# Will this change to a Trainium2 kernel pass its check?

The kernel runs 3 model parts in a row (tinyllama, hgrn, minicpm2) on the 8 cores of one Trainium2 chip. It is written with Tile and Bass and kept as a source tree under src/, which a build step joins into one file. The check builds it, runs it in the instruction-level simulator with the race detector on, and compares the outputs with a reference. The source before the change passes.

## The change

~~~diff
--- a/src/common/exchange.py
+++ b/src/common/exchange.py
@@ -68,12 +68,12 @@
         for arm in cx.tc.SwitchCoreId([mybir.EngineType.Pool], n=ARMS):
             rank = arm.logical % 8
             peer = _route(arm, rank, 0)
-            for (dst, slot, src), slots in zip(parts, arrived):
-                for to, what in zip(slot(rank), src):
-                    cc.remote_dma(to, what, remote_sem=slots, pid=peer.peer_pid, routing_id=peer.peer_routing_id, dma_engine_mask=peer.peer_dma_mask)
+            for (_, slot, src, senders), slots in zip(parts, arrived):
+                if rank < senders:
+                    cc.remote_dma(slot(rank), src, remote_sem=slots, pid=peer.peer_pid, routing_id=peer.peer_routing_id, dma_engine_mask=peer.peer_dma_mask)
             if rank == 0:
-                for (dst, slot, src), slots in zip(parts, arrived):
-                    engines = len(src) * sum(bin(_route(arm, r, 0).peer_dma_mask).count("1") for r in range(8))
+                for (dst, _, _, senders), slots in zip(parts, arrived):
+                    engines = sum(bin(_route(arm, r, 0).peer_dma_mask).count("1") for r in range(senders))
                     cc.wait_inc(slots, engines, acquire=[dst])
         self._sent(name)
 def _route(arm, sender, receiver):
--- a/src/minicpm2/finish.py
+++ b/src/minicpm2/finish.py
@@ -4,16 +4,9 @@
 def run(cx):
     nc, x = cx.nc, cx["x4_all"]
     recv, landing = cx["recv3"], cx["landing"]
-    groups = [slice(32 * i, 32 * i + SEQS) for i in range(4)]
-    last = (recv[:], lambda r: [recv[rows, r] for rows in groups], [cx["part3"][rows] for rows in groups])
-    before = (landing[:], lambda r: [landing[:, r]], [cx["y1_own"][:].rearrange("p g c -> p (g c)")])
-    cx.exchange.send_to_rank0("y2", [last, before])
+    before = cx["y1_own"][:].rearrange("p g c -> p (g c)")
+    cx.exchange.send_to_rank0("y2", [(recv[:], lambda r: recv[:, r], cx["part3"][:], 8), (landing[:], lambda r: landing[:, r], before, OWNERS)])
     yield
-    out = cx.outs[1].rearrange("(g p) (r c) -> g p r c", p=128, r=OWNERS)
-    for arm in cx.tc.SwitchCoreId([mybir.EngineType.SP], n=128):
-        if arm.logical % 8 == 0:
-            for g in range(3):
-                nc.sync.dma_start(out=out[g], in_=landing[:, :OWNERS, g * 256 : g * 256 + 256])
     ps = cx.bank([128, 384], F32, (1,))
     def add(r):
         nc.tensor.matmul(ps[:], lhsT=cx["ident"][:], rhs=recv[:, r, :], start=r == 0, stop=r == 7)
@@ -27,6 +20,11 @@
     y = cx.tile("y2", [128, 384], BF16)
     nc.vector.tensor_copy(y[:], ps[:])
     for i in range(4):
-        nc.sync.dma_start(out=cx.outs[2][:, i * 384 : i * 384 + 384], in_=y[32 * i : 32 * i + SEQS, :])
+        nc.scalar.dma_start(out=cx.outs[2][:, i * 384 : i * 384 + 384], in_=y[32 * i : 32 * i + SEQS, :])
+    out = cx.outs[1].rearrange("(g p) (r c) -> g p r c", p=128, r=OWNERS)
+    for arm in cx.tc.SwitchCoreId([mybir.EngineType.SP], n=128):
+        if arm.logical % 8 == 0:
+            for g in range(3):
+                nc.sync.dma_start(out=out[g], in_=landing[:, :OWNERS, g * 256 : g * 256 + 256])
     yield
 
--- a/src/minicpm2/mix.py
+++ b/src/minicpm2/mix.py
@@ -15,8 +15,7 @@
     nc.vector.tensor_copy(pT[:], ps[:])
     nc.scalar.copy(p_new[:SEQS], new[:])
     yield
-    out = cx.bank([128, 6, 64], F32, (6,))
-    nc.vector.memset(out[:], 0.0)
+    out = cx["mixed3"]
     for q in range(6):
         for k in range(BLOCKS + 1):
             for i in range(4):
--- a/src/minicpm2/mlp.py
+++ b/src/minicpm2/mlp.py
@@ -4,6 +4,8 @@
 from src.minicpm2.qkv import gained
 def up(cx):
     nc = cx.nc
+    out = cx.live["down3"] = cx.bank([128, 384], F32, (0,))
+    nc.vector.memset(out[:], 0.0)
     h, scale = gained(cx, cx["x4_all"], "minicpm2_g_m", "h4")
     gate, lift = (cx.bank([SEQS, HIDDEN], F32, (n,)) for n in (4, 5))
     for k in range(KT):
@@ -13,15 +15,14 @@
     side, hid = cx.tile("side3", [SEQS, HIDDEN], BF16), cx.tile("hid3", [SEQS, HIDDEN], BF16)
     nc.scalar.activation(out=side[:], in_=gate[:], func=ACT.Silu, scale=scale[:])
     nc.vector.scalar_tensor_tensor(out=hid[:], in0=lift[:], scalar=scale[:], in1=side[:], op0=ALU.mult, op1=ALU.mult)
+    yield
     ps = cx.bank([120, 4, SEQS], BF16, (6,))
     for k in range(4):
         transpose.to_bank(cx, ps[:, k, :], [(0, hid[:, k * 120 : k * 120 + 120])])
     nc.vector.tensor_copy(cx.tile("hidT3", [120, 4, SEQS], BF16)[:], ps[:])
     yield
 def down(cx):
-    nc, hid = cx.nc, cx["hidT3"]
-    ps = cx.bank([128, 384], F32, (0,))
-    nc.vector.memset(ps[:], 0.0)
+    nc, hid, ps = cx.nc, cx["hidT3"], cx["down3"]
     for i in range(4):
         for k in range(4):
             nc.tensor.matmul(ps[32 * i : 32 * i + SEQS, :], lhsT=hid[:, k, :], rhs=cx.stream.ktile("wd3", k)[:, i * 384 : i * 384 + 384], start=k == 0, stop=k == 3)
--- a/src/minicpm2/plan.py
+++ b/src/minicpm2/plan.py
@@ -31,7 +31,7 @@
     Load("wq3", "gatesB", "qkv3", by_ktiles(KT, 320, 4, lambda ins: [(at, ins["minicpm2_w_" + x]) for at, x in ((0, "q"), (192, "k"), (256, "v"))])),
     Load("v_past", "tail", "mix", _past("minicpm2_v_past")),
     Load("wp3", "tail", "proj3", rows_192("minicpm2_w_o_own")),
-    Load("wgu3", "qkv3", "up3", by_ktiles(KT, 960, 1, lambda ins: [(0, ins["minicpm2_w_gate"]), (480, ins["minicpm2_w_up"])])),
+    Load("wgu3", "scores", "up3", by_ktiles(KT, 960, 1, lambda ins: [(0, ins["minicpm2_w_gate"]), (480, ins["minicpm2_w_up"])])),
     Load("wd3", "mix", "up3", [([120, 4, 1536], _down)]),
 ]
 EXCHANGES = {
--- a/src/minicpm2/scores.py
+++ b/src/minicpm2/scores.py
@@ -3,6 +3,8 @@
 from src.minicpm2.config import PAIRS, ROWS
 def run(cx):
     nc, kT, qz = cx.nc, cx["kT3"], cx["qz"]
+    mixed = cx.live["mixed3"] = cx.bank([128, 6, 64], F32, (6,))
+    nc.vector.memset(mixed[:], 0.0)
     ps = cx.bank([ROWS, 1024], F32, (2,))
     for lo, hi in ((0, 512), (512, 641)):
         for j in range(PAIRS):
--- a/src/schedule.py
+++ b/src/schedule.py
@@ -124,20 +124,21 @@
     some(few, 1)
     some(turning, 2)
     go(few)
+    go(turning, finish2.reduce(cx, TAIL, TAIL, 6))
     some(scale, 1)
-    up, stored = mlp2.up(cx, B, (3, 4), scale), finish1.store(cx, C, (0, 1))
-    some(turning, 2)
-    some(stored, 2)
+    up = mlp2.up(cx, B, (3, 4), scale)
     some(up, 2)
-    go(finish2.reduce(cx, TAIL, TAIL, 6), turning, stored)
+    go(finish1.store(cx, C, (0, 1)))
     return up
 def minicpm2(cx, b):
     asking, scored, mixed = qkv3.run(cx), scores.run(cx), mix.run(cx)
     cx.stream.hold(some(asking, 1))
+    d = project2.run(cx, BODY, C, 6)
+    some(d, 2)
+    go(asking)
     cx.stream.feed("wgu3")
-    go(project2.run(cx, BODY, C, 6), asking)
     some(scored, 1)
-    go(b, scored)
+    go(d, b, scored)
     cx.stream.feed("wd3")
     go(mlp2.down(cx, B, (4, 5, 7)), mixed)
     scale = mlp2.row(cx, BODY)
@@ -145,14 +146,9 @@
     go(mlp2.up(cx, BODY, (2, 3), scale))
     go(project3.run(cx), mlp2.down(cx, BODY, (4, 5, 6)), mlp2.down(cx, A, (4, 5, 6)))
     raised = mlp3.up(cx)
-    some(raised, 12)
-    go(finish2.reduce(cx, B, B, 2))
-    finish2.turn(cx, B, 3)
-    go(raised, mlp3.down(cx), finish2.reduce(cx, BODY, BODY, 2), finish2.reduce(cx, A, A, 1))
-    finish2.turn(cx, C, 3)
-    finish2.turn(cx, A, 4)
-    last = finish3.run(cx)
-    some(last, 1)
-    matmul.keep_warm(cx, 10240, 5)
-    go(last)
+    some(raised, 13)
+    go(finish2.reduce(cx, B, B, 2), raised, mlp3.down(cx), finish2.reduce(cx, BODY, BODY, 2), finish2.reduce(cx, A, A, 1))
+    for chunk, bank in ((B, 3), (C, 4), (A, 5)):
+        finish2.turn(cx, chunk, bank)
+    go(finish3.run(cx))
 
--- a/src/tinyllama/plan.py
+++ b/src/tinyllama/plan.py
@@ -12,8 +12,8 @@
     ("xg1_allA", 4096, "in", "upA"), ("xg1_allB", 4096, "in", "upB"), ("xg1_allC", 4096, "in", "upC"),
     ("row2", 512, "upA", "upC", 3), ("hid1A", 1536, "upA", "downA"), ("hid1B", 1536, "upB", "downB"), ("hid1C", 1536, "upC", "downB"),
     ("part1", 4096, "downA", "gatesB", 2), ("recv1A", 4096, "upA", "upC"), ("recv1B", 4096, "upA", "gatesA"), ("recv1C", 4096, "upA", "gatesA"),
-    ("y0", 512, "upC", "qkv3", 3), ("y0_rows", 4096, "gatesA", "tail", 2),
-    ("y0_allA", 4096, "upA", "gatesA"), ("y0_allB", 4096, "upA", "proj2"), ("y0_allC", 4096, "upA", "tail"),
+    ("y0", 512, "upC", "qkv3", 3), ("y0_rows", 4096, "gatesA", "qkv3", 2),
+    ("y0_allA", 4096, "upA", "gatesA"), ("y0_allB", 4096, "upA", "proj2"), ("y0_allC", 4096, "upA", "qkv3"),
 ]
 def _p_major(name, chunk):
     def piece(k):
~~~

## Review

The change touches the exchange, the minicpm2 stages, the schedule and tinyllama's plan. Which files make up src/ and which of them hold the code for memory, streams and banks?

~~~text
$ wc -l src/*
    1 src/NAME
  206 src/build.py
   33 src/common/arena.py
    6 src/common/chunks.py
   48 src/common/consts.py
   28 src/common/ctx.py
   80 src/common/exchange.py
   20 src/common/glu.py
   13 src/common/matmul.py
   58 src/common/norm.py
   26 src/common/pipeline.py
   26 src/common/residual.py
   22 src/common/softmax.py
   65 src/common/stream.py
   14 src/common/timeline.py
    6 src/common/transpose.py
   38 src/common/vectors.py
    9 src/common/weave.py
   13 src/hgrn/config.py
   23 src/hgrn/finish.py
   41 src/hgrn/gates.py
   63 src/hgrn/mlp.py
   50 src/hgrn/plan.py
   20 src/hgrn/project.py
   19 src/hgrn/scan.py
    8 src/main.py
   14 src/minicpm2/cache.py
   16 src/minicpm2/config.py
   31 src/minicpm2/finish.py
   39 src/minicpm2/mix.py
   29 src/minicpm2/mlp.py
   41 src/minicpm2/plan.py
   21 src/minicpm2/project.py
   57 src/minicpm2/qkv.py
   12 src/minicpm2/scores.py
  157 src/schedule.py
  122 src/tinyllama/attention.py
   14 src/tinyllama/config.py
   26 src/tinyllama/finish.py
   48 src/tinyllama/inputs.py
   61 src/tinyllama/mlp.py
   65 src/tinyllama/plan.py
   25 src/tinyllama/project.py
   34 src/tinyllama/qkv.py
 1748 total
~~~

The listing gave 44 files, and memory, streams and banks most likely sit in src/common/arena.py, src/common/stream.py and src/common/ctx.py. How does src/common/arena.py place tiles, and what decides when one may reuse the bytes of another?

~~~text
$ cat -n src/common/arena.py | sed -n '1,33p'
1	import random
2	from src.common.timeline import STAGE
3	LIMIT = 207 * 1024
4	ALIGN = 32
5	TRIES = 4000
6	def solve(buffers):
7	    rows = []
8	    for name, size, first, last, *slots in buffers:
9	        step, slots = -(-size // ALIGN) * ALIGN, slots[0] if slots else 1
10	        rows.append((step * slots, name, STAGE[first], STAGE[last], step, slots))
11	    assert len({r[1] for r in rows}) == len(rows), "two buffers share a name"
12	    tops = []
13	    for seed in range(TRIES):
14	        shuffle = random.Random(seed)
15	        weight = {r[1]: r[0] * (r[3] - r[2] + 2) * shuffle.uniform(0.4, 1.0) for r in rows}
16	        places, top = _place(sorted(rows, key=lambda r: (-weight[r[1]], r[1])))
17	        if top <= LIMIT:
18	            return places
19	        tops.append(top)
20	    raise AssertionError(f"no room: {min(tops)}; needed by stage {_needed(rows)}")
21	def _place(rows):
22	    placed, places = [], {}
23	    for total, name, first, last, step, slots in rows:
24	        at = 0
25	        for low, high in sorted((o, o + t) for o, t, f, l in placed if f <= last and first <= l):
26	            if at + total <= low:
27	                break
28	            at = max(at, high)
29	        placed.append((at, total, first, last))
30	        places[name] = (at, step, slots)
31	    return places, max(o + t for o, t, _, _ in placed)
32	def _needed(rows):
33	    return {stage: sum(r[0] for r in rows if r[2] <= n <= r[3]) for stage, n in STAGE.items()}
~~~

Arena places rows so that two overlap in bytes only if their STAGE intervals do not meet, with a random search under 207 * 1024. How does src/common/ctx.py turn these places into tiles?

~~~text
$ cat -n src/common/ctx.py | sed -n '1,28p'
1	from concourse import mybir
2	BF16, F32, I32 = mybir.dt.bfloat16, mybir.dt.float32, mybir.dt.int32
3	ALU, ACT = mybir.AluOpType, mybir.ActivationFunctionType
4	BANK = 2048
5	class Ctx:
6	    def __init__(self, tc, ins, outs, sbuf, psum, places):
7	        self.tc, self.nc, self.ins, self.outs = tc, tc.nc, ins, outs
8	        self.sbuf, self.psum, self.places = sbuf, psum, places
9	        self.live, self.turns = {}, {}
10	        self.pid = self.nc.sync.partition_id()
11	    def tile(self, name, shape, dtype, chunk=""):
12	        place = name + chunk if name + chunk in self.places else name
13	        offset, step, slots = self.places[place]
14	        turn = self.turns.get(place, 0)
15	        self.turns[place] = turn + 1
16	        size = 2 if dtype == BF16 else 4
17	        for n in shape[1:]:
18	            size *= n
19	        assert size <= step, f"{name}: {size} bytes in a buffer of {step}"
20	        t = self.sbuf.tile(list(shape), dtype, offset=offset + (turn % slots) * step, name=f"{name}{turn}")
21	        self.live[name + chunk] = t
22	        return t
23	    def __getitem__(self, name):
24	        return self.live[name]
25	    def bank(self, shape, dtype, ring):
26	        turn = self.turns.get(ring, 0)
27	        self.turns[ring] = turn + 1
28	        return self.psum.tile(list(shape), dtype, offset=ring[turn % len(ring)] * BANK, name=f"bank{ring[turn % len(ring)]}")
~~~

Which stage numbers does src/common/timeline.py give to the names scores, qkv3, tail, proj3 and up3?

~~~text
$ cat -n src/common/timeline.py | sed -n '1,14p'
1	NAMES = (
2	    "in", "attn",
3	    "proj",
4	    "upA", "upB", "downA", "upC",
5	    "downB",
6	    "gatesA",
7	    "gatesB",
8	    "proj2",
9	    "tail",
10	    "qkv3", "scores", "mix", "proj3",
11	    "up3", "fin3",
12	)
13	STAGE = {name: n for n, name in enumerate(NAMES)}
14	FIRST, LAST = NAMES[0], NAMES[-1]
~~~

In src/common/exchange.py before the change, who increments the arrival semaphores of send_to_rank0, and who waits?

~~~text
$ cat -n src/common/exchange.py | sed -n '1,80p'
1	from concourse import mybir
2	from concourse.replica_groups import get_cc_xor_peer_info
3	from src.common.ctx import F32
4	GROUPS = [list(range(8))]
5	ARMS = 256
6	FROM_ALL = "recv3"
7	SLOTS = 64
8	LOOSE = 6
9	ROWS = "R p f -> S p R f"
10	class Exchange:
11	    def __init__(self, cx, groups):
12	        self.cx, self.groups, self.at, self.todo, self.unread = cx, groups, -1, [], {}
13	        self._open_next()
14	    def _open_next(self):
15	        self.at += 1
16	        if self.at == len(self.groups):
17	            return
18	        cx, group = self.cx, self.groups[self.at]
19	        self.todo = [name for name, _ in group]
20	        self._settle()
21	        landing = [self._landing(*tile) for _, tiles in group for tile in tiles]
22	        slots = SLOTS if self.at == 0 else 2 * len(group)
23	        self.opening = cx.tc.collective(replica_groups=GROUPS, shared_outs=landing, sems=slots, stream=f"group{self.at % 2}")
24	        self.cc = self.opening.__enter__()
25	        self.free = list(self.cc.sems)
26	    def _landing(self, buffer, chunk, shape, dtype):
27	        tile = self.cx.tile(buffer, shape, dtype, chunk)
28	        if buffer == FROM_ALL:
29	            self.cx.nc.gpsimd.memset(tile[:], 0.0)
30	        return tile[:]
31	    def _sent(self, name):
32	        assert self.todo.pop(0) == name, name
33	        if not self.todo:
34	            self.opening.__exit__(None, None, None)
35	            self._open_next()
36	    def _settle(self, loose=LOOSE):
37	        self.free_sources(*list(self.unread)[: max(len(self.unread) - loose, 0)])
38	    def free_sources(self, *names):
39	        for name in names:
40	            if name in self.unread:
41	                cc, slot, count, sources = self.unread.pop(name)
42	                cc.wait_inc(slot, count, acquire_for_writing=sources, block_collective=True)
43	    def finish(self):
44	        self._settle(0)
45	    def hold(self, instruction):
46	        cx = self.cx
47	        gate = cx.nc.gpsimd.memset(cx.tile("tiny", [1, 1], F32)[:], 0.0)
48	        how = mybir.DependencyInfo(mybir.DependencyClass.Sync, mybir.DependencyReason.DATA)
49	        cx.tc.add_manual_dep(gate.ins, instruction.ins.name, how, reason="one exchange after the other")
50	    def send(self, name, parts, form="repeat"):
51	        assert self.todo[0] == name, (self.todo, name)
52	        self._settle()
53	        cc, arrived, read = self.cc, self.free.pop(), self.free.pop()
54	        total = 0
55	        for dst, src, pattern in parts:
56	            total += cc.remote_dma_broadcast_einops(dst, src, remote_sem=arrived, local_sem=read, **{form: pattern})
57	        cc.wait_inc(arrived, total, acquire=[dst for dst, _, _ in parts])
58	        count = len(parts) * self.cx.nc.gpsimd.remote_dma_broadcast_local_sem_inc
59	        self.unread[name] = (cc, read, count, [src for _, src, _ in parts])
60	        self._sent(name)
61	    def send_192(self, name, full, half, sent_full, sent_half):
62	        self.send(name, [(full, sent_full, ROWS), (half[0:64, 1:9], sent_half, ROWS), (half[64:128, 0:8], sent_half, ROWS)])
63	    def send_words(self, name, dst, src):
64	        self.send(name, [(dst[:].bitcast(F32), src[:].bitcast(F32), ROWS)])
65	    def send_to_rank0(self, name, parts):
66	        assert self.todo[0] == name, (self.todo, name)
67	        cx, cc, arrived = self.cx, self.cc, [self.free.pop() for _ in parts]
68	        for arm in cx.tc.SwitchCoreId([mybir.EngineType.Pool], n=ARMS):
69	            rank = arm.logical % 8
70	            peer = _route(arm, rank, 0)
71	            for (dst, slot, src), slots in zip(parts, arrived):
72	                for to, what in zip(slot(rank), src):
73	                    cc.remote_dma(to, what, remote_sem=slots, pid=peer.peer_pid, routing_id=peer.peer_routing_id, dma_engine_mask=peer.peer_dma_mask)
74	            if rank == 0:
75	                for (dst, slot, src), slots in zip(parts, arrived):
76	                    engines = len(src) * sum(bin(_route(arm, r, 0).peer_dma_mask).count("1") for r in range(8))
77	                    cc.wait_inc(slots, engines, acquire=[dst])
78	        self._sent(name)
79	def _route(arm, sender, receiver):
80	    return get_cc_xor_peer_info(arm.logical - arm.logical % 8 + sender, sender ^ receiver, node_id_4=arm.node_id_4)
~~~

Stage numbers feed the arena alone in the printed lines: tail 11, qkv3 12, scores 13. Hazards so far: bank 6 (mixed3), bank 0 (down3), bytes of y0_rows and wgu3, arrival counts of y2. Which banks does project2.run take, and after which yields?

~~~text
$ cat -n src/hgrn/project.py | sed -n '1,20p'
1	from src.common import matmul, residual
2	from src.common.chunks import within
3	from src.common.ctx import F32
4	from src.tinyllama.project import kept
5	def run(cx, chunk, whole, bank):
6	    nc, n = cx.nc, chunk.n
7	    y = cx["y0" + whole.name][:, :, within(chunk, whole)]
8	    ps = cx.bank([128, 2, n], F32, (bank,))
9	    nc.tensor.matmul(ps[:], lhsT=cx["ident"][:], rhs=y, start=True, stop=False)
10	    for m in range(2):
11	        nc.tensor.matmul(ps[:, m], lhsT=cx.stream.arrived["bias_o"][0][:, m * 128 : m * 128 + 128], rhs=cx["ones_row"][:, :n], start=False, stop=False)
12	    targets = [(ps[:, m], lambda k, m=m: cx.stream.ktile("wp2", k)[:, m * 128 : m * 128 + 128]) for m in range(2)]
13	    last = matmul.accumulate(cx, targets, ktiles(cx["z_full" + chunk.name], cx["z_half" + chunk.name]), first=False)
14	    yield last
15	    residual.gather(cx, chunk, kept(cx, chunk, ps, "hgrn_g_m", "xg2", "xn2"), "xg2")
16	    yield
17	    residual.send_sums(cx, chunk, "xg2")
18	    yield
19	def ktiles(full, half):
20	    return [(k, full[:, k, :]) for k in range(8)] + [(8 + j, half[:, 2 * j + 1, :]) for j in range(4)]
~~~

project2.run likely reads its bank in its second step, before scores takes bank 6. Where do the yields of src/minicpm2/mlp.py lie, and does down write all 128 partitions of part3?

~~~text
$ cat -n src/minicpm2/mlp.py | sed -n '1,29p'
1	from src.common import transpose
2	from src.common.ctx import ACT, ALU, BF16, F32
3	from src.minicpm2.config import DEPTH, HIDDEN, KT, SEQS
4	from src.minicpm2.qkv import gained
5	def up(cx):
6	    nc = cx.nc
7	    h, scale = gained(cx, cx["x4_all"], "minicpm2_g_m", "h4")
8	    gate, lift = (cx.bank([SEQS, HIDDEN], F32, (n,)) for n in (4, 5))
9	    for k in range(KT):
10	        for ps, at in ((gate, 0), (lift, HIDDEN)):
11	            last = nc.tensor.matmul(ps[:], lhsT=h[:, k // 2, k % 2, :], rhs=cx.stream.ktile("wgu3", k)[:, at : at + HIDDEN], start=k == 0, stop=k == KT - 1)
12	        yield last
13	    side, hid = cx.tile("side3", [SEQS, HIDDEN], BF16), cx.tile("hid3", [SEQS, HIDDEN], BF16)
14	    nc.scalar.activation(out=side[:], in_=gate[:], func=ACT.Silu, scale=scale[:])
15	    nc.vector.scalar_tensor_tensor(out=hid[:], in0=lift[:], scalar=scale[:], in1=side[:], op0=ALU.mult, op1=ALU.mult)
16	    ps = cx.bank([120, 4, SEQS], BF16, (6,))
17	    for k in range(4):
18	        transpose.to_bank(cx, ps[:, k, :], [(0, hid[:, k * 120 : k * 120 + 120])])
19	    nc.vector.tensor_copy(cx.tile("hidT3", [120, 4, SEQS], BF16)[:], ps[:])
20	    yield
21	def down(cx):
22	    nc, hid = cx.nc, cx["hidT3"]
23	    ps = cx.bank([128, 384], F32, (0,))
24	    nc.vector.memset(ps[:], 0.0)
25	    for i in range(4):
26	        for k in range(4):
27	            nc.tensor.matmul(ps[32 * i : 32 * i + SEQS, :], lhsT=hid[:, k, :], rhs=cx.stream.ktile("wd3", k)[:, i * 384 : i * 384 + 384], start=k == 0, stop=k == 3)
28	    nc.scalar.mul(cx.tile("part3", [128, 384], BF16)[:], ps[:], DEPTH)
29	    yield
~~~

New hazard: the change puts finish2.reduce for B and BODY, both with bank 2, in one go. How do go and some in src/common/weave.py interleave the steps of several stages?

~~~text
$ cat -n src/common/weave.py | sed -n '1,9p'
1	def run(*stages):
2	    for stage in stages:
3	        for _ in stage:
4	            pass
5	def some(stage, units):
6	    out = None
7	    for _ in range(units):
8	        out = next(stage, None)
9	    return out
~~~

weave.run finishes each stage before the next, so the two reduces in bank 2 do not mix. In src/common/residual.py, which banks do gather, send_sums and the reduction take, and do they yield while a bank is still unread?

~~~text
$ cat -n src/common/residual.py | sed -n '1,26p'
1	from src.common import vectors
2	from src.common.ctx import ALU, BF16, F32
3	from src.common.exchange import ROWS
4	def reduce_received(cx, received, residual, out, ring):
5	    nc, n = cx.nc, received.shape[2]
6	    ps = cx.bank([128, n], F32, ring)
7	    for r in range(8):
8	        nc.tensor.matmul(ps[:], lhsT=cx["ident"][:], rhs=received[:, r, :], start=r == 0, stop=r == 7)
9	    nc.vector.tensor_tensor(out=out, in0=ps[:].rearrange("p (m t) -> p m t", m=2), in1=residual, op=ALU.add)
10	def with_gain(cx, chunk, x, gain, name):
11	    n = chunk.n
12	    sent = cx.tile(name, [128, 2, n], BF16)
13	    g = vectors.columns(cx, gain, 2).unsqueeze(2).to_broadcast([128, 2, n])
14	    cx.nc.vector.tensor_tensor(out=sent[:], in0=x, in1=g, op=ALU.mult)
15	    return sent
16	def gather(cx, chunk, sent, name):
17	    every = cx[name + "_all" + chunk.name]
18	    cx.exchange.send(name + chunk.name, [(every[:], sent[:].rearrange("p m t -> p (m t)"), ROWS)])
19	def send_sums(cx, chunk, name):
20	    nc, n, sq = cx.nc, chunk.n, cx["sq" + name + chunk.name]
21	    ps = cx.bank([1, n], F32, (7,))
22	    for m in range(2):
23	        nc.tensor.matmul(ps[:], lhsT=cx["ones"][:], rhs=sq[:, m, :], start=m == 0, stop=m == 1)
24	    sums = cx.tile("sums", [1, n], F32)
25	    nc.vector.tensor_copy(sums[:], ps[:])
26	    cx.exchange.send(f"{name} sums {chunk.name}", [(cx["sums_all" + name + chunk.name][:], sums[:], "R p f -> S (R p) f")])
~~~

Which intervals do sums_all, sq and other shared buffers have in src/common/consts.py?

~~~text
$ cat -n src/common/consts.py | sed -n '1,48p'
1	from src.common.ctx import ALU, BF16, F32
2	from src.common.timeline import FIRST, LAST
3	MASKED = -(2.0**100)
4	BUFFERS = [
5	    ("ident", 256, FIRST, LAST),
6	    ("ident32", 512, FIRST, LAST),
7	    ("ones32", 512, FIRST, LAST),
8	    ("ones", 2, FIRST, LAST),
9	    ("power", 4, FIRST, LAST),
10	    ("warm", 1024, FIRST, LAST),
11	    ("turn", 256, FIRST, "attn"),
12	    ("dup", 512, FIRST, "attn"),
13	    ("mask", 256, FIRST, "attn"),
14	    ("vec", 44 * 4, FIRST, LAST),
15	    ("tiny", 32, FIRST, LAST, 40),
16	    ("sums", 512, "proj", "proj3", 4),
17	    ("sums_all", 512, FIRST, "proj3", 10),
18	    ("pre", 2048, "upA", "proj3", 2),
19	    ("side", 512, "upA", "proj3", 2),
20	    ("lift", 256, "upA", "proj3", 2),
21	    ("sq", 512, "proj", "qkv3", 3),
22	]
23	def _diagonal(nc, t, value, base, columns):
24	    nc.gpsimd.affine_select(out=t, in_=t, compare_op=ALU.not_equal, fill=value, base=base, pattern=[[-1, columns]], channel_multiplier=1)
25	def identity(cx, name, dtype):
26	    t = cx.tile(name, [128, 128], dtype)
27	    cx.nc.gpsimd.memset(t[:], 0.0)
28	    _diagonal(cx.nc, t[:], 1.0, 0, 128)
29	def warm(cx):
30	    cx.nc.vector.memset(cx.tile("warm", [128, 512], BF16)[:], 0.0)
31	def build(cx):
32	    nc = cx.nc
33	    nc.vector.memset(cx.tile("ones32", [128, 128], F32)[:], 1.0)
34	    nc.vector.memset(cx.tile("ones", [128, 1], BF16)[:], 1.0)
35	    nc.vector.memset(cx.tile("power", [128, 1], F32)[:], -0.5)
36	    t = cx.tile("turn", [128, 128], BF16)
37	    nc.gpsimd.memset(t[:], 0.0)
38	    for block in range(4):
39	        up = block % 2 == 0
40	        _diagonal(nc, t[:, block * 32 : block * 32 + 32], -1.0 if up else 1.0, -32 * block + (-32 if up else 32), 32)
41	    dup = cx.tile("dup", [128, 2, 128], BF16)
42	    for i, name in enumerate(("ident", "turn")):
43	        src = cx[name][:, 0:64].unsqueeze(1).to_broadcast([128, 2, 64])
44	        nc.gpsimd.tensor_scalar(out=dup[:, i].rearrange("p (h e) -> p h e", h=2), in0=src, scalar1=0.125, scalar2=None, op0=ALU.mult)
45	    nc.vector.memset(cx.tile("ones_row", [1, 128], BF16)[:], 1.0)
46	    t = cx.tile("mask", [128, 128], BF16)
47	    nc.gpsimd.memset(t[:], 0.0)
48	    nc.gpsimd.affine_select(out=t[:], in_=t[:], compare_op=ALU.is_ge, fill=MASKED, base=0, pattern=[[-1, 128]], channel_multiplier=1)
~~~

src/common/consts.py line 21 ends sq at qkv3 while wgu3 now starts at scores, yet send_sums of project2 BODY would read sq after wgu3 is fed. Which docs lines describe pool.tile with offset and its waits?

~~~text
$ grep -rnE '\boffset=(N|[a-z0-9])|tile.{0,60}`offset`|last (use|access|reader).{0,60}tile|tile.{0,80}(overlapp|older tile|earlier tile|previous tile)' docs
(library or docs, not printed)
~~~

The answer lies in docs/trainium-docs/programming-models/02-tile.md around line 48, which says overlapping offsets still get waits on a first write. Does that section say what becomes of a tile read after an overlapping tile was written, as sq would be after wgu3?

~~~text
$ cat -n docs/trainium-docs/programming-models/02-tile.md | sed -n '44,70p'
(library or docs, not printed)
~~~

The Tile offsets section answers it: for tiles placed with offset=, a first write waits for the last use of tiles that were written before it on those bytes, so where a wgu3 tile lies on the bytes of sq, a late read of sq delays its load. remote_dma's increment stays unread, and the result of the packing search is open. Does the run agree that the changed kernel passes?

## Verdict

1. The change reorders minicpm2, takes banks 6 and 0 early, starts wgu3 at scores, extends y0_rows and y0_allC, and trims the y2 sends.
2. Bank 6: project2 fills and likely reads it (kept was not opened) in its first two steps, before scores takes mixed3. send_sums uses bank 7, mlp2.up B 3 and 4, mlp2.down B 4, 5, 7. Closed but for kept.
3. Bank 0: between mlp3.up and down come banks 4, 5, 6 and 2. Closed. weave.run is sequential, so both reduces in bank 2 are ordered.
4. The weightiest risk: sq ends at qkv3, yet send_sums reads it after wgu3 (scores) is fed. Where they share bytes, Tile makes the load wait for that last use; the PE matmul needs no wgu3 load, so no cycle appears. Delay only.
5. y2: part3 is written on 128 partitions (scalar.mul), so whole rows may go. Each part has its own semaphore; senders and counted ranks match (8 and OWNERS), and the reader takes landing[:, :OWNERS]. The increment per remote_dma was not read; the old formula makes mask bits likely. Open, small.
6. Arena: qkv3 loses wgu3, 12 * 1920 = 23040, and gains 8192 + 4096 = 12288. A placement is likely; the search result is open.

Forecast: passes.

## The check

~~~text
tile_stack_tinyllama_hgrn_minicpm2.py: 42 modules, 1581 lines
Relative error of output 0 in the simulator: 5.338e-03
Relative error of output 1 in the simulator: 7.073e-03
Relative error of output 2 in the simulator: 7.207e-03
1 passed
~~~

## What the pass rests on

The run passed, so no cycle came of sq or bank 6. The bank 6 order was left open at kept, imported by src/hgrn/project.py from src/tinyllama/project.py. Which engines read the bank in kept, and in what order?

~~~text
$ cat -n src/tinyllama/project.py | sed -n '1,25p'
1	from src.common import matmul, residual
2	from src.common.ctx import ACT, BF16, F32
3	from src.tinyllama.config import KT
4	def run(cx, chunk, bank):
5	    nc, mix, own, n = cx.nc, cx["mix_all" + chunk.name], cx.stream.arrived["x_own"][0], chunk.n
6	    ps = cx.bank([128, 2, n], F32, (bank,))
7	    for m in range(2):
8	        nc.tensor.matmul(ps[:, m], lhsT=own[:, chunk.lo // 128, m * 128 : m * 128 + 128], rhs=cx["ident"][:], start=m == 0, stop=False)
9	    targets = [(ps[:, m], lambda k, m=m: cx.stream.ktile("wo1", k)[:, m * 128 : m * 128 + 128]) for m in range(2)]
10	    ktiles = [(k, mix[:, k // 2, (k % 2) * n : (k % 2) * n + n]) for k in range(KT)]
11	    yield matmul.accumulate(cx, targets, ktiles[:1], first=False, last=False)
12	    last = matmul.accumulate(cx, targets, ktiles[1:], first=False)
13	    sent = kept(cx, chunk, ps, "tinyllama_g_m", "xg1", "xn1")
14	    yield last
15	    residual.gather(cx, chunk, sent, "xg1")
16	    yield
17	    residual.send_sums(cx, chunk, "xg1")
18	    yield
19	def kept(cx, chunk, ps, gain, name, to):
20	    nc, n = cx.nc, chunk.n
21	    sent = residual.with_gain(cx, chunk, ps[:], gain, name)
22	    sq, xn = cx.tile("sq", [128, 2, n], BF16, name + chunk.name), cx.tile(to, [128, 2, n], F32, chunk.name)
23	    nc.scalar.activation(out=sq[:], in_=ps[:], func=ACT.Square)
24	    nc.scalar.copy(xn[:], ps[:])
25	    return sent
~~~

Which lines of src/ now name the stage d, the early bank mixed3 and the sender count?

~~~text
$ grep -rnE 'some\(d, |go\(d, |mixed3|senders' src
src/minicpm2/mix.py:18:    out = cx["mixed3"]
src/minicpm2/scores.py:6:    mixed = cx.live["mixed3"] = cx.bank([128, 6, 64], F32, (6,))
src/schedule.py:137:    some(d, 2)
src/schedule.py:141:    go(d, b, scored)
src/common/norm.py:36:    nc, (senders, tokens) = cx.nc, sums.shape
src/common/norm.py:38:    nc.tensor.matmul(ps[:], lhsT=sums, rhs=cx["ones32"][:senders, 0:1], start=True, stop=True)
src/common/exchange.py:71:            for (_, slot, src, senders), slots in zip(parts, arrived):
src/common/exchange.py:72:                if rank < senders:
src/common/exchange.py:75:                for (dst, _, _, senders), slots in zip(parts, arrived):
src/common/exchange.py:76:                    engines = sum(bin(_route(arm, r, 0).peer_dma_mask).count("1") for r in range(senders))
~~~

The lines answer it: with_gain reads the bank on DVE (src/common/residual.py line 14), then kept reads it twice on ACT. The mixed3 memset is on DVE too, so the order of the steps at src/schedule.py lines 137 and 140 decides. Does the kernel still build when the second step of d follows the first of scored?

some(d, 2) at line 137 of src/schedule.py lets kept read the project2 BODY sums in bank 6 before scores takes that bank as mixed3 and clears it with a DVE memset. With one step, only the matmuls precede. The memset must then wait for the last use of the old bank, while with_gain's read of it stands behind the memset on DVE, whose order manual_schedule fixes. The two wait on each other, so the build should stop with a deadlock over tile slots, before the 8 cores run.

~~~diff
--- a/src/schedule.py
+++ b/src/schedule.py
@@ -134,7 +134,7 @@
     asking, scored, mixed = qkv3.run(cx), scores.run(cx), mix.run(cx)
     cx.stream.hold(some(asking, 1))
     d = project2.run(cx, BODY, C, 6)
-    some(d, 2)
+    some(d, 1)
     go(asking)
     cx.stream.feed("wgu3")
     some(scored, 1)
~~~

Likely a deadlock at the build: Tile's scheduler should report the DVE memset of mixed3 waiting for a tile slot in bank 6, held by the project2 BODY sums whose DVE read is queued behind it.

~~~text
tile_stack_tinyllama_hgrn_minicpm2.py: 42 modules, 1581 lines
E   concourse.bass_interp.DeadlockException: Deadlock detected!
E   Tile bank6_3838 (needed by I-3839, InstMemset from src/minicpm2/scores.py:7) is waiting for a slot of tag 'offset=12288 bytes=2048 bufs=1 align_bytes=32' of pool 'banks' (bufs=1); all of that tag's slots are held by bank6_3729.
E   If the tiles on a line above must be live at the same time, raise bufs= for their tag or give some of them another tag.
E   If tiles on the same bytes must be live at the same time, give one of them other bytes, for example with offset= or a larger ring window.
Core 0 deadlocked waiting for tile slot bank6_3838 (space=PSUM, bytes=262144, tag=Some("offset=12288 bytes=2048 bufs=1 align_bytes=32_banks_98")) in I-3839
(cores stuck: [0]; every core's waits and its program are in check.log)
1 failed
~~~

## Why

In the passing version, src/schedule.py runs some(d, 2) before the first step of scored. So kept issues its reads of the project2 BODY sums in bank 6, one of them with_gain's nc.vector.tensor_tensor, before src/minicpm2/scores.py takes bank 6 as mixed3 and clears it with nc.vector.memset. With some(d, 1), that memset was written ahead of with_gain's read on the same engine, and the build stopped with a deadlock: the memset's tile bank6_3838 waited for the slot held by bank6_3729. This bears out the bank 6 order alone; the runs do not isolate the y2 sender counts, the early bank 0 or the sq bytes. In these versions, the kernel held where the sums in bank 6 were read before the memset of mixed3's bank, and failed where that DVE memset preceded with_gain's DVE read.

Read before the verdict: src/common/arena.py:1-33, src/common/ctx.py:1-28, src/common/timeline.py:1-14, src/common/exchange.py:1-80, src/hgrn/project.py:1-20, src/minicpm2/mlp.py:1-29, src/common/weave.py:1-9, src/common/residual.py:1-26, src/common/consts.py:1-48, docs/trainium-docs/programming-models/02-tile.md:44-70.
